# Will this change to a Trainium2 kernel pass its check?

The kernel runs 3 model parts in a row (mamba780, stable3, mt5d) on the 8 cores of one Trainium2 chip. It is written with Tile and Bass and kept as a source tree under src/, which a build step joins into one file. The check builds it, runs it in the instruction-level simulator with the race detector on, and compares the outputs with a reference. The source before the change passes.

## The change

~~~diff
--- a/src/schedule.py
+++ b/src/schedule.py
@@ -85,6 +85,7 @@
         s_load.head_weights(g, s, ins, at.pid)
         for names, tiles in ((("w_q", "w_k", "w_v"), (t.wq, t.wk, t.wv)), (("w_ck", "w_cv", "w_cq"), (t.wck, t.wcv, t.wcq))):
             t_load.heads(g, ins, at.pid, names, tiles)
+        s_load.rest_weights(g, s, ins, at.pid)
         values.clear(g, s, at)
         project.turn(g, s, at)
         project.product(g, s, at)
@@ -107,7 +108,6 @@
         softmax.weights(g, s, at, 2)
         nc.sync.wait_ge(g.pe.sem, at.scored)
         t_load.rows(g, ins, "mem", t.mem)
-        t_load.out_weights(g, ins, "w_o", t.wo)
         values.values(g, s, at, v_loads, 0)
         values.values(g, s, at, v_loads, 1)
         values.new_weights(g, s, at)
@@ -132,9 +132,7 @@
     with g.section("own attention"):
         t_norm.norm(g, t, at, t.x, 0)
         nc.sync.wait_ge(g.pe.sem, g.pe.n)
-        s_load.rest_weights(g, s, ins, at.pid)
-        for name, tile in (("w_gate", t.wg), ("w_up", t.wu)):
-            t_load.rows(g, ins, name, tile)
+        t_load.out_weights(g, ins, "w_o", t.wo)
         own_attention.projections(g, t, at)
         own_attention.scores(g, t, at)
         src.values()
@@ -147,7 +145,8 @@
         halves = add_out.add_out(g, t, at, t.every1, t.wo, t.x, t.x1)
         nc.sync.wait_ge(g.pe.sem, at.added)
         t_load.out_weights(g, ins, "w_co", t.wco)
-        t_load.rows(g, ins, "w_down", t.wd)
+        for name, tile in (("w_gate", t.wg), ("w_up", t.wu), ("w_down", t.wd)):
+            t_load.rows(g, ins, name, tile)
         t_norm.norm(g, t, at, t.x1, 1, halves)
         q = t_norm.project(g, t, at, t.wcq, 3)
         t_norm.spread(g, t, at)
~~~

## Review

The change moves s_load.rest_weights, the w_o load and the w_gate and w_up loads within src/schedule.py. What order of loads, waits and sections surrounds those lines in the source before the change?

~~~text
$ cat -n src/schedule.py | sed -n '1,80p'
1	from types import SimpleNamespace
2	from concourse import mybir
3	import concourse.bass as bass
4	from src.common import consts
5	from src.common.clock import warm
6	from src.common.tables import EXP_TANH, LOG_EXP, switch
7	from src.mamba780 import conv, decay, finish, gate, links, mix
8	from src.mamba780 import load as m_load
9	from src.mamba780 import norm as m_norm
10	from src.mt5d import add_out, cross_attention, forward, own_attention, prepare, source
11	from src.mt5d import load as t_load
12	from src.mt5d import norm as t_norm
13	from src.stable3 import config as sc
14	from src.stable3 import keys, masks, out, project, queries, scores, softmax, values
15	from src.stable3 import load as s_load
16	from src.stable3 import norm as s_norm
17	Engine = mybir.EngineType
18	ORDERED = {Engine.PE, Engine.Activation, Engine.DVE, Engine.Pool}
19	INT32 = mybir.dt.int32
20	def by_core(columns):
21	    return columns.rearrange("t (r c) -> t r c", r=8)
22	def mamba(g, m, s, t, at, x, ins, outs, turns):
23	    nc = g.nc
24	    with g.section("mamba in"):
25	        at.x = g.stream.vectors("m_x", nc.scalar, [(m.x, m.x[:], ins["mamba780_x"][:, :])])
26	        at.early = g.stream.vectors("m_early", nc.scalar, m_load.early(m, ins))
27	        at.rows = g.stream.vectors("rows", nc.scalar, g.vectors.loads)
28	        at.pid = nc.sync.partition_id()
29	        at.late = g.stream.vectors("m_late", nc.sync, m_load.late(m, ins, at.pid))
30	        at.w_pair = g.stream.vectors("m_pair", nc.sync, m_load.pair(m, ins))
31	        m_load.gate(g, m, ins, at)
32	        m_load.weights(g, m, ins, at, at.pid)
33	        s_load.cache(g, s.k, ins["stable3_k_past"], range(1))
34	        s_vectors = g.stream.vectors("s_vectors", nc.sync, s_load.vectors(s, ins))
35	        s_load.cache(g, s.k, ins["stable3_k_past"], range(1, 12))
36	        s_load.projections(g, s, ins)
37	        switch(g, LOG_EXP)
38	        at.ready = consts.build(g)
39	        at.cleared = links.clear(g, m)
40	        queries.clear(g, s)
41	        masks.masks(g, s, at)
42	        s_norm.constants(g, s, s_vectors)
43	        conv.diagonals(g, m, at, range(3, 5), at.early, 7)
44	        m_norm.norm(g, m, at)
45	        decay.steps(g, m, at)
46	        warm(g, 5, 4)
47	        switch(g, EXP_TANH)
48	        conv.diagonals(g, m, at, range(0, 3), at.late, 6)
49	        at.pair = conv.conv(g, m, at, m.w_pair, at.w_pair, (3, 2), (4, 5))
50	        decay.fade(g, m, at)
51	        at.vectors = g.vectors.turn(g, at.rows, 7)
52	        gate.gate(g, m, at)
53	        links.links(g, m, at)
54	        conv.skips(g, m, at)
55	        at.val = conv.conv(g, m, at, m.w_val, at.w_val, (0, 3), (6, 7))
56	        warm(g, 5, 5)
57	        links.weighted(g, m, at)
58	        warm(g, 5, 3)
59	        mix.mix(g, m, at)
60	        warm(g, 5, 3)
61	        mix.parts(g, m, at)
62	        switch(g, LOG_EXP)
63	    x.deal(m.every[:].bitcast(INT32), m.mine[:].bitcast(INT32), "R p S c -> S p R c")
64	    with g.section("turn a"):
65	        turns.turn("ADADADADADADADAD")
66	    with g.section("mamba out"):
67	        finish.finish(g, m, at)
68	    x.gather(m.y0[:], m.y[:], "R p c -> S p R c")
69	    nc.gpsimd.dma_start(out=by_core(outs[0][:, :]), in_=m.y0[:])
70	    with g.section("turn b"):
71	        turns.turn("ADADADADADADAD")
72	def stable(g, m, s, t, at, x, ins, outs, turns):
73	    nc = g.nc
74	    with g.section("attention"):
75	        own = s_load.residual(g, s, m.y0, nc.gpsimd.partition_id())
76	        s_norm.stats(g, s, at, m.y0)
77	        warm(g, 2, 14, m.y0)
78	        s_norm.norm(g, s, at, m.y0)
79	        warm(g, 2, 6)
80	        project.project(g, s, at)
~~~

The change moves four load calls in src/schedule.py. What stands in the second half of that file, where the moved calls lie and the sections follow each other?

~~~text
$ cat -n src/schedule.py | sed -n '80,159p'
80	        project.project(g, s, at)
81	        v_loads = s_load.cache(g, s.v, ins["stable3_v_past"], range(8))
82	        nc.sync.wait_ge(*own)
83	        nc.sync.wait_ge(g.pe.sem, at.h_read)
84	        v_loads += s_load.cache(g, s.v, ins["stable3_v_past"], range(8, 12))
85	        s_load.head_weights(g, s, ins, at.pid)
86	        for names, tiles in ((("w_q", "w_k", "w_v"), (t.wq, t.wk, t.wv)), (("w_ck", "w_cv", "w_cq"), (t.wck, t.wcv, t.wcq))):
87	            t_load.heads(g, ins, at.pid, names, tiles)
88	        values.clear(g, s, at)
89	        project.turn(g, s, at)
90	        project.product(g, s, at)
91	        queries.queries(g, s, at)
92	        scores.scores(g, s, at, 0)
93	        scored = [at.scored]
94	        project.spread(g, s, at)
95	        softmax.new_scores(g, s, at)
96	        scores.rows(g, s, at, 0, scored[0])
97	        scores.scores(g, s, at, 1)
98	        scored.append(at.scored)
99	        scores.scores(g, s, at, 2)
100	        softmax.powers(g, s, at, 0)
101	        scores.rows(g, s, at, 1, scored[1])
102	        softmax.weights(g, s, at, 0)
103	        softmax.powers(g, s, at, 1)
104	        scores.rows(g, s, at, 2, at.scored)
105	        softmax.weights(g, s, at, 1)
106	        softmax.powers(g, s, at, 2)
107	        softmax.weights(g, s, at, 2)
108	        nc.sync.wait_ge(g.pe.sem, at.scored)
109	        t_load.rows(g, ins, "mem", t.mem)
110	        t_load.out_weights(g, ins, "w_o", t.wo)
111	        values.values(g, s, at, v_loads, 0)
112	        values.values(g, s, at, v_loads, 1)
113	        values.new_weights(g, s, at)
114	        values.values(g, s, at, v_loads, 2)
115	        values.finish(g, s, at)
116	    x.gather(s.every[:, :32 * sc.B].rearrange("p (r h b) -> p r h b", r=8, h=sc.HEADS), s.mix[:], "R p h b -> S p R h b")
117	    src = source.Source(g, t)
118	    with g.section("source"):
119	        prepare.prepare(g, t)
120	        src.turn("ADADAD")
121	    with g.section("head out"):
122	        span = slice(0, sc.HEAD_OUT)
123	        out.add(g, s.y_head, s.x_head, 2, span, out.multiply(g, s, s.wo_head, 2, span))
124	    x.gather(t.x[:], s.y_head[:], "R p c -> S p R c")
125	    with g.section("source keys"):
126	        src.keys(0)
127	        src.keys(1)
128	    return src
129	def decoder(g, s, t, at, x, ins, outs, src):
130	    nc = g.nc
131	    every1, every2 = (e[:].rearrange("p (r t) -> p r t", r=8) for e in (t.every1, t.every2))
132	    with g.section("own attention"):
133	        t_norm.norm(g, t, at, t.x, 0)
134	        nc.sync.wait_ge(g.pe.sem, g.pe.n)
135	        s_load.rest_weights(g, s, ins, at.pid)
136	        for name, tile in (("w_gate", t.wg), ("w_up", t.wu)):
137	            t_load.rows(g, ins, name, tile)
138	        own_attention.projections(g, t, at)
139	        own_attention.scores(g, t, at)
140	        src.values()
141	        own_attention.mix(g, t, at)
142	    x.gather(every1, t.mix[:], "R p t -> S p R t")
143	    with g.section("clock a"):
144	        warm(g, 7, 13)
145	    mid, tail = slice(0, sc.MID_OUT), slice(sc.MID_OUT, sc.REST_OUT)
146	    with g.section("cross attention"):
147	        halves = add_out.add_out(g, t, at, t.every1, t.wo, t.x, t.x1)
148	        nc.sync.wait_ge(g.pe.sem, at.added)
149	        t_load.out_weights(g, ins, "w_co", t.wco)
150	        t_load.rows(g, ins, "w_down", t.wd)
151	        t_norm.norm(g, t, at, t.x1, 1, halves)
152	        q = t_norm.project(g, t, at, t.wcq, 3)
153	        t_norm.spread(g, t, at)
154	        t_norm.queries(g, t, at, q, 3)
155	        cross_attention.scores(g, t, at)
156	        done = out.multiply(g, s, s.wo_rest, 2, mid)
157	        cross_attention.softmax(g, t, at)
158	        cross_attention.mix(g, t, at)
159	        out.add(g, s.y_rest, s.x_rest, 2, mid, done)
~~~

rest_weights moves from line 135 to after line 87, w_o from line 110 into own attention after the wait of line 134, and w_gate and w_up behind the wait of line 148. Where over src/ are wo_rest, wo_head, t.wo, wco, wg, wu, wd and the stream built or placed?

~~~text
$ grep -rnE 'wo_rest|wo_head|\bwo\b|\bwco\b|\bwg\b|\bwu\b|\bwd\b|class Stream|def load' src
src/stable3/plan.py:12:        take(first, "wo_head", [c.HEAD, 32, c.HEAD_OUT], BF16)
src/stable3/plan.py:13:        take(first, "wo_rest", [c.HEAD, 32, c.REST_OUT], BF16)
src/stable3/load.py:25:    g.stream.load(p.wo_head, p.wo_head[:], rows[:, :, bass.ds(pid * c.HEAD_OUT, c.HEAD_OUT)])
src/stable3/load.py:28:    g.stream.load(p.wo_rest, p.wo_rest[:, :, :c.MID_OUT], rows[:, :, bass.ds(pid * c.MID_OUT + 768, c.MID_OUT)])
src/stable3/load.py:29:    g.stream.load(p.wo_rest, p.wo_rest[:, :, c.MID_OUT:], rows[:, :, bass.ds(pid * c.TAIL_OUT + c.INNER, c.TAIL_OUT)])
src/schedule.py:110:        t_load.out_weights(g, ins, "w_o", t.wo)
src/schedule.py:123:        out.add(g, s.y_head, s.x_head, 2, span, out.multiply(g, s, s.wo_head, 2, span))
src/schedule.py:136:        for name, tile in (("w_gate", t.wg), ("w_up", t.wu)):
src/schedule.py:147:        halves = add_out.add_out(g, t, at, t.every1, t.wo, t.x, t.x1)
src/schedule.py:149:        t_load.out_weights(g, ins, "w_co", t.wco)
src/schedule.py:150:        t_load.rows(g, ins, "w_down", t.wd)
src/schedule.py:156:        done = out.multiply(g, s, s.wo_rest, 2, mid)
src/schedule.py:162:        done = out.multiply(g, s, s.wo_rest, 7, tail)
src/schedule.py:163:        halves = add_out.add_out(g, t, at, t.every2, t.wco, t.x1, t.x2)
src/common/stream.py:2:class Stream:
src/common/stream.py:10:    def load(self, tensor, out, source):
src/mt5d/plan.py:12:            ("mem", [128, c.MT, c.D]), ("wo", [c.OWN, 8, c.D]), ("wco", [c.OWN, 8, c.D]),
src/mt5d/plan.py:13:            ("wg", [128, c.KT, c.HID]), ("wu", [128, c.KT, c.HID]), ("wd", [128, c.HT, c.D]),
src/mt5d/forward.py:10:    for weights, bank in ((p.wg, 3), (p.wu, 6)):
src/mt5d/forward.py:15:    g.finished(p.wg, p.wu, p.xt, g.arena.pairs[1], g.arena.pairs[3])
src/mt5d/forward.py:35:        done = accumulate(g, ps, ((p.hid[:, m, :], p.wd[:, m, c.HALF * half:c.HALF * (half + 1)]) for m in range(c.HT)))
src/mt5d/forward.py:37:    g.finished(p.hid, p.wd, p.parts, g.arena.pairs[2])
src/build.py:158:def load(name):
~~~

Tile wo_rest is loaded in two g.stream.load calls, lines 28 and 29 of src/stable3/load.py. wo_head and wo_rest are placed in src/stable3/plan.py lines 12 and 13, the decoder tiles are listed in src/mt5d/plan.py lines 12 and 13, and class Stream is in src/common/stream.py. How does Stream.load choose queue, semaphore and wait?

~~~text
$ cat -n src/common/stream.py | sed -n '1,60p'
1	DEPTH = 8
2	class Stream:
3	    def __init__(self, tc):
4	        self.tc, self.nc = tc, tc.nc
5	        self.ring = [tc.alloc_semaphore(f"load{i}") for i in range(DEPTH)]
6	        self.counts, self.issued, self.done = [0] * DEPTH, 0, None
7	        self.flight = DEPTH
8	    def enter(self, done):
9	        self.counts, self.done = [0] * DEPTH, done
10	    def load(self, tensor, out, source):
11	        slot = self.issued % DEPTH
12	        sem = self.ring[slot]
13	        if self.counts[slot]:
14	            self.nc.sync.wait_ge(sem, self.counts[slot])
15	        before = (self.issued - self.flight) % DEPTH
16	        if self.flight < DEPTH and self.counts[before]:
17	            self.nc.sync.wait_ge(self.ring[before], self.counts[before])
18	        self.nc.sync.dma_start(out=out, in_=source).then_inc(sem, 16)
19	        self.issued += 1
20	        self.counts[slot] += 16
21	        self.done[(sem, self.counts[slot])] = [tensor[:]]
22	        return sem, self.counts[slot]
23	    def vectors(self, name, engine, loads, *sources):
24	        sem, count = self.tc.alloc_semaphore(name), 16 * len(loads)
25	        for _, out, source in loads:
26	            engine.dma_start(out=out, in_=source).then_inc(sem, 16)
27	        self.done[(sem, count)] = [t[:] for t in {id(t): t for t in [*sources, *(t for t, _, _ in loads)]}.values()]
28	        return sem, count
~~~

Stream.load uses nc.sync and a ring of 8 semaphores, waits for the older load of its slot if the counts, which enter sets to 0, show one, and records done. wo_rest lies in region first behind wo_head. Where over src/ are the regions made and the plans, flight and enter used?

~~~text
$ grep -rnE 'class Arena|class Region|\.again\(|\.flight|\.enter\(|stream\.done|Region\(|Plan\(|def again|def take|def finished|\.gaps|\.spare' src
src/main.py:27:        m, s = MambaPlan(arena), StablePlan(arena)
src/main.py:28:        t = DecoderPlan(arena, s.spare, s.gaps)
src/stable3/plan.py:5:        def take(region, name, shape, dtype):
src/stable3/plan.py:8:        keys, values, first, second, third = (x.again() for x in (r.keys, r.values, r.first, r.second, r.third))
src/stable3/plan.py:14:        take(r.values.again(49920), "h", [128, c.D], BF16)
src/stable3/plan.py:32:        work = r.third.again()
src/stable3/plan.py:41:        self.spare = work
src/stable3/plan.py:42:        self.gaps = [second, first, r.rest]
src/mamba780/plan.py:6:        work = r.values.again()
src/mamba780/plan.py:7:        def take(region, name, shape, dtype):
src/mamba780/plan.py:10:        first, second = r.first.again(), r.second.again()
src/mamba780/plan.py:33:        inbox = r.values.again(55040)
src/common/section.py:15:    def finished(self, *tensors):
src/common/section.py:28:        p.stream.enter(self.done)
src/common/arena.py:5:class Region:
src/common/arena.py:8:    def again(self, skip=0):
src/common/arena.py:9:        return Region(self.arena, self.start + skip, self.end)
src/common/arena.py:10:    def take(self, name, shape, dtype, owner=None):
src/common/arena.py:21:class Arena:
src/common/arena.py:27:            setattr(self, name, Region(self, start, end))
src/common/stream.py:7:        self.flight = DEPTH
src/common/stream.py:15:        before = (self.issued - self.flight) % DEPTH
src/common/stream.py:16:        if self.flight < DEPTH and self.counts[before]:
src/common/consts.py:7:        def take(name, shape, dtype):
src/mt5d/plan.py:5:        def take(region, name, shape, dtype):
src/mt5d/plan.py:10:        keys, values = r.keys.again(), r.values.again()
~~~

Regions come from src/common/arena.py, sections from src/common/section.py, and mamba780/plan.py line 10 also makes a region from first with again(). flight is set at src/common/stream.py line 7. How does Section build its waits, and what does leaving it do with stream counts?

~~~text
$ cat -n src/common/section.py | sed -n '1,80p'
1	class Count:
2	    def __init__(self, tc, name):
3	        self.sem, self.n = tc.alloc_semaphore(name), 0
4	    def up(self, instruction):
5	        instruction.then_inc(self.sem, 1)
6	        self.n += 1
7	        return self.n
8	class Program:
9	    def __init__(self, tc, arena, consts, vectors, stream):
10	        self.tc, self.nc, self.arena, self.consts, self.vectors, self.stream = tc, tc.nc, arena, consts, vectors, stream
11	        self.pe, self.act, self.dve, self.pool = (Count(tc, n) for n in ("pe", "act", "dve", "pool"))
12	        self.open = None
13	    def section(self, name):
14	        return Section(self, name)
15	    def finished(self, *tensors):
16	        for count in (self.pe, self.act, self.dve, self.pool):
17	            if count.n:
18	                self.open.done.setdefault((count.sem, count.n), []).extend(t[:] for t in tensors)
19	class Section:
20	    def __init__(self, program, name):
21	        self.program, self.done = program, {}
22	        self.guard = program.tc.tile_critical(name=name, done=self.done)
23	    def __enter__(self):
24	        p = self.program
25	        for count in (p.pe, p.act, p.dve, p.pool):
26	            count.n = 0
27	        p.open = self
28	        p.stream.enter(self.done)
29	        self.guard.__enter__()
30	        return self
31	    def __exit__(self, *error):
32	        self.program.open = None
33	        return self.guard.__exit__(*error)
~~~

Section passes done to tile_critical and resets the counts. Which tiles does src/mamba780/plan.py place in region first, and in which order?

~~~text
$ cat -n src/mamba780/plan.py | sed -n '1,50p'
1	from src.common.arena import BF16, F32
2	from src.mamba780 import config as c
3	class Plan:
4	    def __init__(self, r):
5	        self.tensors = []
6	        work = r.values.again()
7	        def take(region, name, shape, dtype):
8	            tensor = region.take("m_" + name, shape, dtype, self.tensors)
9	            setattr(self, name, tensor)
10	        first, second = r.first.again(), r.second.again()
11	        take(first, "w_pair", [128, c.KT, 256], BF16)
12	        take(first, "w_val", [128, c.KT, c.OWN], BF16)
13	        take(first, "w_z", [128, c.KT, c.OWN], BF16)
14	        take(second, "w_o", [128, c.TILES, c.D], BF16)
15	        for name, shape, dtype in (
16	            ("x", [128, c.D], BF16), ("x_own", [128, c.OUT], BF16), ("w_dt", [128, c.KT, c.HEADS], BF16),
17	            ("g_a", [128, c.KT], BF16), ("skip", [128, c.HEADS], BF16),
18	            ("dt_bias", [128, c.HEADS], BF16), ("a_log", [128, c.HEADS], BF16), ("taps", [c.TAPS, 5 * 128], BF16),
19	            ("xt", [128, c.KT, 128], BF16), ("junk", [128, c.D], BF16), ("ssq", [128, 1], F32), ("rstd", [128, 1], F32),
20	            ("log", [128, 1], F32), ("rdiag", [128, 128], F32), ("rb", [128, 128], F32),
21	            ("z", [128, c.HEADS], F32), ("z_abs", [128, c.HEADS], F32), ("z_exp", [128, c.HEADS], F32), ("z_log", [128, c.HEADS], F32),
22	            ("dt", [128, c.HEADS], F32), ("ea", [128, c.HEADS], F32), ("adt", [128, c.HEADS], F32),
23	            ("adt_up", [128, c.HEADS, 128], F32), ("fade", [128, c.HEADS, 128], BF16),
24	            ("taps_t", [128, 5 * c.TAPS], F32), ("tap_diag", [128, 5, c.TAPS, 128], BF16), ("skip_diag", [128, c.TILES, 128], BF16),
25	            ("wide", [128, 5, 3 + 128], BF16), ("tanh", [128, 5, 128], F32), ("ut", [128, 5, 128], BF16),
26	            ("gm", [128, 128], BF16), ("link", [128, c.HEADS, 128], BF16), ("vd", [128, c.HEADS, 128], BF16),
27	            ("gate", [128, c.TILES, 128], F32), ("gate_tanh", [128, c.TILES, 128], F32), ("sg", [128, c.TILES, 128], F32),
28	            ("sgo", [128, c.TILES, 128], F32), ("m", [128, c.TILES, 128], BF16), ("mg", [128, c.TILES, 128], BF16),
29	            ("m2", [128, c.TILES, 128], BF16), ("mine", [128, 8, c.PART], BF16),
30	            ("sq", [128, 1], F32), ("sq_log", [128, 1], F32), ("r2", [128, 1], F32), ("y", [128, c.OUT], BF16),
31	        ):
32	            take(work, name, shape, dtype)
33	        inbox = r.values.again(55040)
34	        take(inbox, "every", [128, 8, c.PART], BF16)
35	        take(inbox, "y0", [128, 8, c.OUT], BF16)
~~~

In mamba780/plan.py w_pair, w_val and w_z lie in first. In src/schedule.py the sections after line 159 use wg, wu, wd and wo_rest: where do the later sections start and what do they read?

~~~text
$ cat -n src/schedule.py | sed -n '159,225p'
159	        out.add(g, s.y_rest, s.x_rest, 2, mid, done)
160	    x.gather(every2, t.cmix[:], "R p t -> S p R t")
161	    with g.section("cross out"):
162	        done = out.multiply(g, s, s.wo_rest, 7, tail)
163	        halves = add_out.add_out(g, t, at, t.every2, t.wco, t.x1, t.x2)
164	        out.add(g, s.y_rest, s.x_rest, 7, tail, done)
165	    x.gather(t.rests[:], s.y_rest[:], "R p c -> S p R c")
166	    with g.section("forward"):
167	        g.stream.vectors("t_own", nc.sync, [(t.x2_own, t.x2_own[:], t.x2[:, bass.ds(at.pid * 96, 96)])], t.x2)
168	        t_norm.norm(g, t, at, t.x2, 2)
169	        nc.scalar.preload_act_table(forward.GELU)
170	        forward.hidden(g, t, at)
171	        t_norm.spread(g, t, at)
172	        forward.activate(g, t, at)
173	        forward.parts(g, t, at)
174	    x.deal(t.every3[:], t.parts[:], "R p S c -> S p R c")
175	    nc.sync.dma_start(out=by_core(outs[1][:, :768]), in_=t.x[:])
176	    nc.sync.dma_start(out=by_core(outs[1][:, 768:1536]), in_=t.rests[:, :, :sc.MID_OUT])
177	    nc.sync.dma_start(out=by_core(outs[1][:, 1536:]), in_=t.rests[:, :, sc.MID_OUT:])
178	    with g.section("last"):
179	        forward.finish(g, t)
180	    x.gather(t.last[:], t.y[:], "R p c -> S p R c")
181	    nc.sync.dma_start(out=by_core(outs[2][:, :]), in_=t.last[:])
182	def run(g, m, s, t, x, ins, outs):
183	    at = SimpleNamespace(pb={}, st={}, diag={}, powers={}, qb={})
184	    m.g_o = g.vectors.add(ins["mamba780_g_o"])
185	    t.gains = [g.vectors.add(ins["mt5d_" + name]) for name in ("g_a", "g_c", "g_m")]
186	    turns = keys.Keys(g, s)
187	    mamba(g, m, s, t, at, x, ins, outs, turns)
188	    src = stable(g, m, s, t, at, x, ins, outs, turns)
189	    decoder(g, s, t, at, x, ins, outs, src)
~~~

forward reads wg, wu and wd, cross out reads wo_rest and wco, both later sections. Which tensors do the g.finished calls over src/ name, mainly for w_val, w_z, keys and wo_rest?

~~~text
$ grep -rnE 'finished\(|at\.added|at\.h_read|at\.scored|sync\.' src
src/stable3/norm.py:10:    g.finished(p.turn, p.gain, p.gb)
src/stable3/norm.py:27:    g.finished(y0, p.sums, p.weights, p.mean, p.h, p.sq, p.var, p.mean2, p.log, p.rstd, k.eps6)
src/stable3/norm.py:40:        at.h_read = pe.up(turned)
src/stable3/norm.py:41:        (nc.scalar if letter == "A" else nc.vector).wait_ge(pe.sem, at.h_read)
src/stable3/norm.py:48:    g.finished(y0, p.mean, p.h, p.rstd, p.gain, p.ht, k.ident, g.arena.pairs[0], g.arena.pairs[2], g.arena.pairs[3])
src/stable3/queries.py:7:    g.finished(p.q)
src/stable3/queries.py:24:    g.finished(p.q, p.qb, k.ident, g.arena.pairs[0], g.arena.pairs[2])
src/stable3/masks.py:18:    g.finished(p.by_seq, p.third, p.by_pair, p.by_head, p.by_side, p.weights, k.ident32)
src/stable3/values.py:9:    g.finished(p.pb, p.every)
src/stable3/values.py:22:    g.finished(p.p_spread, p.by_pair, p.p_new, p.by_head, p.new_diag, k.ident32, g.arena.pairs[3])
src/stable3/values.py:38:    g.finished(p.pb, *p.v[2 * n:2 * n + 2], g.arena.pairs[2])
src/stable3/values.py:48:    g.finished(p.v_new, p.new_diag, p.mix, g.arena.pairs[2])
src/stable3/project.py:14:    g.finished(p.ht, *p.w, *g.arena.pairs[1:3])
src/stable3/project.py:22:    g.finished(p.q, p.k_raw, p.v_new, p.turn, p.straight, p.swap, *g.arena.pairs[1:3])
src/stable3/project.py:39:    g.finished(p.q, p.k_raw, p.k_new, p.turn, p.straight, p.swap, p.product)
src/stable3/project.py:49:    g.finished(p.product, p.s_new, p.s_spread, p.by_seq)
src/stable3/scores.py:19:    at.scored = pe.up(last)
src/stable3/scores.py:20:    g.finished(p.qb, *p.k[2 * n:2 * n + 2], banks)
src/stable3/scores.py:29:    g.finished(p.st, banks)
src/stable3/softmax.py:14:    g.finished(p.s_spread, p.third, p.new, p.by_side, p.mask, g.arena.pairs[2])
src/stable3/softmax.py:26:    g.finished(p.top, p.st, p.mask, p.shift_by, p.e, p.total, p.p_new, p.new)
src/stable3/softmax.py:39:    g.finished(p.e, p.total, p.p_new, p.inverse, p.p, p.pb)
src/stable3/out.py:8:    g.finished(p.every, weights, g.arena.pairs[bank // 2])
src/stable3/out.py:13:    g.finished(y, x, g.arena.pairs[bank // 2])
src/stable3/keys.py:25:        g.finished(g.consts.ident, g.arena.pairs[3], *self.p.k[start:-(-self.count // c.TURNS)])
src/mamba780/mix.py:20:    g.finished(p.skip_diag, p.ut, p.vd, p.link, p.mg, p.m, p.m2, p.sg, p.sgo, g.arena.pairs[2])
src/mamba780/mix.py:34:    g.finished(p.w_o, p.mg, p.m2, p.mine, k.ones, *g.arena.pairs[:3])
src/mamba780/norm.py:31:    g.finished(p.x, p.xt, p.g_a, p.junk, p.ssq, p.log, p.rstd, p.rdiag, p.rb, k.ident, k.ident32, k.ones32, k.eps5, *g.arena.pairs[:2])
src/mamba780/decay.py:26:    g.finished(p.xt, p.w_dt, p.z, p.z_abs, p.z_exp, p.z_log, p.dt, p.ea, p.adt, p.adt_up, p.rstd, p.dt_bias, p.a_log, k.upto32, g.arena.pairs[1])
src/mamba780/decay.py:35:    g.finished(p.adt_up, p.fade, k.after32, g.arena.pairs[0])
src/mamba780/links.py:9:    g.finished(p.wide, p.vd)
src/mamba780/links.py:21:    g.finished(p.ut, p.gm, p.fade, p.link, k.upto32, g.arena.pairs[1])
src/mamba780/links.py:35:    g.finished(p.ut, p.vd, p.dt, k.ident, g.arena.pairs[1])
src/mamba780/gate.py:20:    g.finished(p.w_z, p.xt, p.gate, p.gate_tanh, p.sg, p.sgo, g.vectors.columns, p.rb, g.arena.pairs[1])
src/mamba780/conv.py:25:    g.finished(p.taps, p.taps_t, p.tap_diag, k.ident, g.arena.pairs[bank // 2])
src/mamba780/conv.py:32:    g.finished(p.skip, p.skip_diag, k.ident)
src/mamba780/conv.py:54:    g.finished(p.ut, p.tanh, p.wide, p.tap_diag, p.rb, p.xt, weights, g.arena.pairs[banks[0] // 2], g.arena.pairs[banks[1] // 2])
src/mamba780/finish.py:17:    g.finished(p.every, p.sq, p.sq_log, p.r2, p.y, p.x_own, k.ident, k.eps5, g.arena.pairs[0])
src/schedule.py:28:        at.pid = nc.sync.partition_id()
src/schedule.py:82:        nc.sync.wait_ge(*own)
(81 lines in all)
~~~

Of the g.finished calls, gate.py line 20 lists w_z and conv.py line 54 weights; the listing shows part of 81 lines. Which page in docs/ explains tile_critical, the done argument and tensors without an entry in done?

~~~text
$ grep -rnE 'done=|tile_critical' docs
(library or docs, not printed)
~~~

The grep in docs pointed to trainium-docs/programming-models/02-tile.md lines 118 to 160. How does Tile share ordering with a section under done, per engine and at its entry?

~~~text
$ cat -n docs/trainium-docs/programming-models/02-tile.md | sed -n '116,166p'
(library or docs, not printed)
~~~

By line 153, with done= a body instruction is held behind prior work on the tensors it touches; line 154 covers aliases, and by line 118 Tile puts no waits between the instructions of one body. Which instructions read w_pair, w_val and w_z, the older tenants of region first, where wo_rest lies?

~~~text
$ grep -rnE 'w_z|w_val|w_pair|weights\[|KT =|KT,|OWN =|^D =' src/mamba780
src/mamba780/config.py:1:D = 1536
src/mamba780/config.py:2:KT = D // 128
src/mamba780/config.py:3:OWN = 3072 // 8
src/mamba780/gate.py:9:    nc.tensor.wait_ge(*at.w_z)
src/mamba780/gate.py:11:        done = accumulate(g, ps[:, m, :], ((p.w_z[:, kt, 128 * m:128 * m + 128], p.xt[:, kt, :]) for kt in range(c.KT)))
src/mamba780/gate.py:20:    g.finished(p.w_z, p.xt, p.gate, p.gate_tanh, p.sg, p.sgo, g.vectors.columns, p.rb, g.arena.pairs[1])
src/mamba780/plan.py:11:        take(first, "w_pair", [128, c.KT, 256], BF16)
src/mamba780/plan.py:12:        take(first, "w_val", [128, c.KT, c.OWN], BF16)
src/mamba780/plan.py:13:        take(first, "w_z", [128, c.KT, c.OWN], BF16)
src/mamba780/plan.py:16:            ("x", [128, c.D], BF16), ("x_own", [128, c.OUT], BF16), ("w_dt", [128, c.KT, c.HEADS], BF16),
src/mamba780/plan.py:19:            ("xt", [128, c.KT, 128], BF16), ("junk", [128, c.D], BF16), ("ssq", [128, 1], F32), ("rstd", [128, 1], F32),
src/mamba780/conv.py:40:        done = accumulate(g, ps[:, m, :], ((weights[:, kt, 128 * m:128 * m + 128], p.xt[:, kt, :]) for kt in range(c.KT)))
src/mamba780/load.py:16:    return [(p.w_pair, p.w_pair[:], get(ins, "w_u").rearrange("(p k) c -> p k c", k=c.KT)[:, :, c.INNER:])]
src/mamba780/load.py:24:    at.w_z = g.stream.load(p.w_z, p.w_z[:], ins["mamba780_w_z"].rearrange("(p k) c -> p k c", k=c.KT))
src/mamba780/load.py:27:    at.w_val = g.stream.load(p.w_val, p.w_val[:], u[:, :, bass.ds(pid * c.OWN, c.OWN)])
~~~

The looks showed w_z read in gate.py line 11 and weights in conv.py line 40, both by accumulate and both listed in g.finished. The slot waits and section orders that were read show no open hazard of memory or queue. Does the changed kernel pass the check?

## Verdict

1. The change moves the wo_rest loads into attention (after line 87), the wo loads into own attention, and the wg and wu loads into cross attention, behind the wait of line 148.
2. Bytes of wo_rest: it lies in region first behind wo_head, and mamba780/plan.py takes w_pair, w_val and w_z from first too. Their readers are in section mamba in; gate.py line 20 and conv.py line 54 list them as finished. By 02-tile.md line 153, with done= a body instruction is held behind prior work on the tensors it touches. By line 154, tensors put on common bytes with alloc_sbuf_tensor_at, each with its own name and no hand-built SBTensorHandle, count as aliases, and accesses to them are kept in order outside a body and across its edges.
3. Reads: wo is read in cross attention (line 147), wo_rest at lines 156 and 162, wg and wu in forward.py. Each is loaded in an earlier section, and Stream.load lists it in done under each semaphore and count, so Tile adds the wait.
4. Counts: within one section, stream.py line 14 waits for the older load of a slot before the slot is used again.
5. Deadlock: the sync waits of lines 108, 134 and 148 stay, and the added loads ahead of line 108 wait for earlier loads and for work of earlier sections.
6. The heaviest risk is step 2; it closes. Unread, among others: the bodies of own_attention.py and cross_attention.py, where a fault is unlikely.

Forecast: passes.

## The check

~~~text
tile_stack_mamba780_stable3_mt5d.py: 46 modules, 1524 lines
Relative error of output 0 in the simulator: 3.768e-03
Relative error of output 1 in the simulator: 4.823e-03
Relative error of output 2 in the simulator: 7.770e-03
1 passed
~~~

## What the pass rests on

The changed kernel passed with relative errors 3.768e-03, 4.823e-03 and 7.770e-03. The order to test is the boundary between the section that loads wo and the section whose add_out reads it without tickets. Does the check report an unordered access to wo when the load stands in the body of its reader?

The wo loads stand in own attention and add_out reads wo in cross attention. Stream.load lists wo in done of the earlier section, so Tile adds the wait of the PE at the later section. add_out has tickets=() and puts no wait of its own on these loads, and Tile adds none between instructions of one body. With the wo loads moved just ahead of add_out in cross attention, the PE matmuls should read wo with nothing ordering them behind the DMAs, which should be reported as a data race.

~~~diff
--- a/src/schedule.py
+++ b/src/schedule.py
@@ -132,7 +132,6 @@
     with g.section("own attention"):
         t_norm.norm(g, t, at, t.x, 0)
         nc.sync.wait_ge(g.pe.sem, g.pe.n)
-        t_load.out_weights(g, ins, "w_o", t.wo)
         own_attention.projections(g, t, at)
         own_attention.scores(g, t, at)
         src.values()
@@ -142,6 +141,7 @@
         warm(g, 7, 13)
     mid, tail = slice(0, sc.MID_OUT), slice(sc.MID_OUT, sc.REST_OUT)
     with g.section("cross attention"):
+        t_load.out_weights(g, ins, "w_o", t.wo)
         halves = add_out.add_out(g, t, at, t.every1, t.wo, t.x, t.x1)
         nc.sync.wait_ge(g.pe.sem, at.added)
         t_load.out_weights(g, ins, "w_co", t.wco)
~~~

Data race: RaceCondition on tile t_wo between the DMA writes on the sync queue and the PE matmuls of add_out line 15; less likely a read of uninitialized or conflicting bytes of t_wo is reported first.

~~~text
tile_stack_mamba780_stable3_mt5d.py: 46 modules, 1524 lines
E   concourse.bass_interp.WorkerRaceCondition: Worker process crashed during simulation: 1 (exit code 1), 3 (exit code 1), 4 (exit code 1), 5 (exit code 1), 8 (exit code 1)
E   Worker 1 raised bass_rust.RaceCondition: Single-core race (core 0)
E   READ(timed_kernel/t_wo_228) without proper synchronization with prior op WRITE(timed_kernel/t_wo_228) that updates load2 to 128, but this READ only waited on load2 >= 112. The prior op is SDMA packets on HWDGE queue of SP (qSPDynamicHW) engines 0,1,2,3,4,5,6,7,8,9,10,11,12,13,14,15 (#69 on engine 0).
E   Prior Instruction I-2571 :  SP DMACopy wait:S[load2]>=112 out=[dt.bfloat16@timed_kernel/t_wo_228_set:[[6144, 96], [1536, 4], [1, 768]]] in=[dt.bfloat16@mt5d_w_o_set:[[768, 96], [147456, 4], [1, 768]]] queue=qSPDynamicHW mode=Copy oob_is_err=True cce_op=AluOpType.bypass single_packet=False ant_dge_precooked=True  update:S[load2]+=16 layer=timed_kernel
E   Current Instruction I-2576 :  PE Matmult wait:S[DMAHOSTGEN1_88]>=32 out=[dt.float32@pair2_set:[[1024, 96], [1, 384]]] in=[dt.bfloat16@timed_kernel/t_wo_228_set:[[6144, 96], [1, 384]], dt.bfloat16@timed_kernel/t_every1_234_set:[[768, 96], [1, 96]]] start_tensor_calc=False stop_tensor_calc=False tile_size=(128, 128) tile_position=(0, 0)  layer=timed_kernel
E   Prior WRITE AP: PhysicalAccessPattern(ap=[[6144, 96], [1536, 4], [1, 768]], offset=0, dtype=dt.bfloat16, dynamic_ap_info=None, memref='timed_kernel/t_wo_228', memsetref='timed_kernel/t_wo_228_set', shape_register=None, bass_ap=None)
E   Current READ AP: PhysicalAccessPattern(ap=[[6144, 96], [1, 384]], offset=0, dtype=dt.bfloat16, dynamic_ap_info=None, memref='timed_kernel/t_wo_228', memsetref='timed_kernel/t_wo_228_set', shape_register=None, bass_ap=None)
E   Shadow view of prior WRITE:2592
E   Shadow view of current READ:2677
E   Prior Instruction Traceback:
E     File "test_sim_stack_mamba780_stable3_mt5d.py", line 1161, in test_tile_stack_mamba780_stable3_mt5d
E       _rtest()
E     File "test_sim_stack_mamba780_stable3_mt5d.py", line 867, in test_tile_stack_mamba780_stable3_mt5d
E       _ret = tile_stack_mamba780_stable3_mt5d_kernel(tc, ins, outs)
E     File "src/main.py:33, in tile_stack_mamba780_stable3_mt5d_kernel
E       schedule__run(g, m, s, t, common_exchange__Exchange(cc), ins, outs)
E     File "src/schedule.py:188, in schedule__run
E       schedule__decoder(g, s, t, at, x, ins, outs, src)
E     File "src/schedule.py:144, in schedule__decoder
E       mt5d_load__out_weights(g, ins, "w_o", t.wo)
E     File "src/mt5d/load.py:15, in mt5d_load__out_weights
E       return [g.stream.load(tile, tile[:, 0::2, :], blocks[:96]),
E     File "src/common/stream.py:18, in load
E       self.nc.sync.dma_start(out=out, in_=source).then_inc(sem, 16)
E   Current Instruction Traceback:
E     File "test_sim_stack_mamba780_stable3_mt5d.py", line 1161, in test_tile_stack_mamba780_stable3_mt5d
E       _rtest()
E     File "test_sim_stack_mamba780_stable3_mt5d.py", line 867, in test_tile_stack_mamba780_stable3_mt5d
E       _ret = tile_stack_mamba780_stable3_mt5d_kernel(tc, ins, outs)
E     File "src/main.py:33, in tile_stack_mamba780_stable3_mt5d_kernel
E       schedule__run(g, m, s, t, common_exchange__Exchange(cc), ins, outs)
E     File "src/schedule.py:188, in schedule__run
E       schedule__decoder(g, s, t, at, x, ins, outs, src)
E     File "src/schedule.py:145, in schedule__decoder
E       halves = mt5d_add_out__add_out(g, t, at, t.every1, t.wo, t.x, t.x1)
E     File "src/mt5d/add_out.py:15, in mt5d_add_out__add_out
E       done = common_pipeline__accumulate(g, ps, ((every[:, mt5d_config__T * r:mt5d_config__T * r + mt5d_config__T], weights[:, r, cols]) for r in range(8)), start=False)
E     File "src/common/pipeline.py:4, in common_pipeline__accumulate
E       last = g.nc.tensor.matmul(out, left, right, start=start and i == 0, stop=stop and i == len(terms) - 1)
E   caused by RuntimeError: in instruction I-2576: OpDebugInfo(OpDebugInfoData { op_name: None, tensorizer_id: None, filename: Some("tile_stack_mamba780_stable3_mt5d.py"), lineno: Some(291), bass_funcname: Some("common_pipeline__accumulate"), kernel_name: Some("test_tile_stack_mamba780_stable3_mt5d:timed_kernel"), 
E   (The other workers' errors are in this exception's `raised`, and on stderr.)
1 failed
~~~

## Why

In src/schedule.py the changed kernel loads t.wo in own attention, and add_out reads it in cross attention. Stream.load enters t.wo in the loading section's done under each load's ring semaphore and count. 02-tile.md states that, for a section with done=, Tile holds later code that depends on how the body used a listed tile until the listed values are reached, and that it puts no waits between the instructions of one body. The break moved the load into add_out's own section, with no ticket passed to add_out: RaceCondition, the write raising load2 to 128 while the PE read had waited only for 112. That run tests t.wo alone; neither run isolates the moves of wo_rest, wg and wu. In these runs, t.wo loaded in a section before its reader's held, and loaded in the reader's own section without a ticket it raced.

Read before the verdict: src/schedule.py:1-80, src/schedule.py:80-159, src/common/stream.py:1-60, src/common/section.py:1-80, src/mamba780/plan.py:1-50, src/schedule.py:159-225, docs/trainium-docs/programming-models/02-tile.md:116-166.
